# Will this change to a Trainium2 kernel pass its check?

The kernel runs 3 model parts in a row (gemma1b, dsv2, olmo1) on the 8 cores of one Trainium2 chip. It is written with Tile and Bass and kept as a source tree under src/, which a build step joins into one file. The check builds it, runs it in the instruction-level simulator with the race detector on, and compares the outputs with a reference. The source before the change passes.

## The change

~~~diff
--- a/src/dsv2/layer.py
+++ b/src/dsv2/layer.py
@@ -17,17 +17,13 @@
         freed[k] = s.dve.up(nc.vector.scalar_tensor_tensor(w[:, k, :], w[:, k, :], g(k), term, ALU.mult, ALU.add))
     else:
         freed[k] = s.dve.up(nc.vector.tensor_scalar(w[:, k, :], w[:, k, :], g(k), None, ALU.mult))
-def fold_kv(env, m, tiles):
+def folding(env, m, w, tiles):
     freed = {}
-    return (m.wkv, m.wtmp, env.c.gain), lambda s, i: [fold(env.nc, s, m, env.c, m.wkv, k, freed) for k in tiles(i)]
-def fold_q(env, m):
-    nc, freed = env.nc, {}
-    with env.lanes.section("dsv2.fold_q", [m.wq, m.wtmp, env.c.gain]) as s:
-        for k in range(G):
-            fold(nc, s, m, env.c, m.wq, k, freed)
+    return (w, m.wtmp, env.c.gain), lambda s, i: [fold(env.nc, s, m, env.c, w, k, freed) for k in tiles(i)]
+def pack_q(env, m):
     with env.lanes.section("dsv2.pack", [m.wq, m.wqr]) as s:
         q = m.wq[:, :G, :].rearrange("p k (h e) -> p k h e", h=2)[:, :, :, 128:192]
-        s.pool.up(nc.gpsimd.tensor_copy(m.wqr[:].rearrange("p k (h e) -> p k h e", h=2), q))
+        s.pool.up(env.nc.gpsimd.tensor_copy(m.wqr[:].rearrange("p k (h e) -> p k h e", h=2), q))
 def pack_kv(env, m):
     with env.lanes.section("dsv2.pack", [m.wkv, m.wkr]) as s:
         kv = m.wkv[:, :G, 512:576].unsqueeze(2).to_broadcast([128, G, 2, 64])
--- a/src/gemma1b/ffn.py
+++ b/src/gemma1b/ffn.py
@@ -29,10 +29,10 @@
         s.release(m.hall0, m.hall1, m.gate, m.up0, m.up1, m.act, *b[:3])
         out = ffn.in_halves(SPLIT, m.parta0, m.parta1)
         _lower(nc, s, m, b[3:7], range(TILES), m.hida, out, ready, 8 * FIRST, (SPLIT, m.parta0, m.parta1), lambda i: other[1](s, i))
-def lift_piece(env, m, first, last, banks=(0, 1, 2)):
+def lift_piece(env, m, first, last, banks=(0, 1, 2), other=((), None)):
     nc, lanes, b = env.nc, env.lanes, [env.banks[i] for i in banks]
-    with lanes.section("gemma.lift", [m.hallc, m.gate, m.up0, m.up1, m.act, m.hidb, *b[: min(3, last - first)]]) as s:
-        _lift(nc, s, m, b[0:3], TILES_ROWS[first:last], m.hidb, lambda k: m.hallc[:, :, k, :], 8 * (OWN - FIRST))
+    with lanes.section("gemma.lift", [m.hallc, m.gate, m.up0, m.up1, m.act, m.hidb, *b[: min(3, last - first)], *other[0]]) as s:
+        _lift(nc, s, m, b[0:3], TILES_ROWS[first:last], m.hidb, lambda k: m.hallc[:, :, k, :], 8 * (OWN - FIRST), between=other[1] and (lambda i: other[1](s, i)))
 def lower_piece(env, m, first, last):
     nc, lanes, b = env.nc, env.lanes, env.banks
     with lanes.section("gemma.lower", [m.hidb, (m.down0, m.down1)[first // SPLIT], (m.down0, m.down1)[(last - 1) // SPLIT], m.partb, *b[3 : 3 + min(3, last - first)]]) as s:
--- a/src/schedule.py
+++ b/src/schedule.py
@@ -93,7 +93,7 @@
     stream.run((down0, [more["w_kv"]], down1, [more["w_q"]], [more["w_lift"]]))
     d_ffn.prepare(env, d.gate0, d.gate1, d.up0)
     d_keys.prepare(env, d)
-    g_ffn.first(env, g, d_layer.fold_kv(env, d, lambda i: [i] if i < 5 else range(5, 9) if i == 8 else []))
+    g_ffn.first(env, g, d_layer.folding(env, d, d.wkv, lambda i: [i] if i < 5 else range(5, 9) if i == 8 else []))
 def dsv2_attention(env, d, g, o):
     nc, tc, stream = env.nc, env.tc, env.stream
     lifts = d_layer.lift_loads(env, d)
@@ -105,7 +105,8 @@
         more = d_layer.attention_loads(env, d)
         stream.batch(lifts[0])
         d_layer.pack_kv(env, d)
-        g_ffn.lift_piece(env, g, 0, 4)
+        g_ffn.lift_piece(env, g, 0, 4, other=d_layer.folding(env, d, d.wq, lambda i: ((0, 1), (2, 3), (4, 5), (6, 7, 8))[i]))
+        d_layer.pack_q(env, d)
         nc.scalar.preload_act_table_set(LOG_EXP)
         g_fold.run(env, g, False, d.y0a)
         r.gather(2, d.y0a[:, :FOLDED, :])
@@ -115,7 +116,6 @@
         stream.sent(env.lanes, [g.pause])
         stream.gate()
         stream.run((more["w_o"], *([load] for load in lifts[1:3])))
-        d_layer.fold_q(env, d)
         nc.scalar.preload_act_table_set(GELU)
         g_ffn.lift_piece(env, g, 4, 7, banks=(3, 4, 0))
         d_ffn.prepare(env, d.up1)
@@ -139,10 +139,10 @@
         r.scatter(1, d.part0[:])
         d_mix.products(env, d, 1)
         r.scatter(2, d.part1[:])
-        g_ffn.lower_piece(env, g, 0, 4)
+        g_ffn.lower_piece(env, g, 0, 3)
         d_attn_out.run(env, d, False)
         r.gather(3, d.h2a[:])
-        g_ffn.lower_piece(env, g, 4, 9)
+        g_ffn.lower_piece(env, g, 3, 9)
         r.scatter(6, g.partb[:])
         d_attn_out.run(env, d, True)
         r.gather(4, d.h2b0[:])
~~~

## Review

In src/schedule.py around the changed calls, in which order do the fold of d.wq, lift_piece, the loads and the lower_piece calls stand?

~~~text
$ cat -n src/schedule.py | sed -n '75,154p'
75	        setup.load_rest(nc, env.ins, env.c, t)
76	        g_mix.run(env, g)
77	        r.scatter(1, g.yhead0[:])
78	        r.scatter(2, g.yhead1[:])
79	        stream.sent(env.lanes)
80	        stream.gate()
81	        stream.run(([lifts[1]], [lifts[2]]))
82	        g_attn_out.run(env, g)
83	        r.gather(3, g.h20[:])
84	        r.gather(4, g.h21[:])
85	        r.gather(5, g.h2c[:])
86	        stream.sent(env.lanes, [g.pause, g.pause, g.pause])
87	        setup.fill_rest(nc, env.lanes, env.arena, env.c, t)
88	def gemma_ffn(env, g, d):
89	    stream = env.stream
90	    stream.gate()
91	    down0, down1 = g_layer.lower_loads(env, g)
92	    more = d_layer.attention_loads(env, d)
93	    stream.run((down0, [more["w_kv"]], down1, [more["w_q"]], [more["w_lift"]]))
94	    d_ffn.prepare(env, d.gate0, d.gate1, d.up0)
95	    d_keys.prepare(env, d)
96	    g_ffn.first(env, g, d_layer.fold_kv(env, d, lambda i: [i] if i < 5 else range(5, 9) if i == 8 else []))
97	def dsv2_attention(env, d, g, o):
98	    nc, tc, stream = env.nc, env.tc, env.stream
99	    lifts = d_layer.lift_loads(env, d)
100	    with Round(tc, [g.sumsa0[:], g.sumsa1[:], d.yall0[:], d.yall1[:], d.latall[:]]) as r:
101	        r.scatter(0, g.parta0[:])
102	        r.scatter(1, g.parta1[:])
103	        stream.sent(env.lanes)
104	        stream.gate()
105	        more = d_layer.attention_loads(env, d)
106	        stream.batch(lifts[0])
107	        d_layer.pack_kv(env, d)
108	        g_ffn.lift_piece(env, g, 0, 4)
109	        nc.scalar.preload_act_table_set(LOG_EXP)
110	        g_fold.run(env, g, False, d.y0a)
111	        r.gather(2, d.y0a[:, :FOLDED, :])
112	        r.gather(3, d.y0a[:, FOLDED:, :])
113	        d_latent.run(env, d)
114	        r.gather(4, d.lat[:])
115	        stream.sent(env.lanes, [g.pause])
116	        stream.gate()
117	        stream.run((more["w_o"], *([load] for load in lifts[1:3])))
118	        d_layer.fold_q(env, d)
119	        nc.scalar.preload_act_table_set(GELU)
120	        g_ffn.lift_piece(env, g, 4, 7, banks=(3, 4, 0))
121	        d_ffn.prepare(env, d.up1)
122	        d_ffn.prepare_lower(env, d)
123	        stream.run(([lifts[3]], d_layer.lower_loads(env, d)[0]))
124	        nc.scalar.preload_act_table_set(LOG_EXP)
125	        d_queries.squares(env, d)
126	        d_queries.products(env, d, 0)
127	        d_keys.rotary(env, d)
128	        d_queries.products(env, d, 1)
129	        d_queries.turn(env, d)
130	        d_keys.run(env, d)
131	    env.nc.gpsimd.tensor_copy(env.c.y0t[:, :, :OWN], d.y0a[:])
132	    d_scores.run(env, d)
133	def dsv2_out(env, d, g, o):
134	    stream = env.stream
135	    with Round(env.tc, [d.sumsx[:], d.sums0[:], d.sums1[:], d.hall2a[:], d.hall2b0[:], d.hall2b1[:], g.sumsb[:]]) as r:
136	        d_mix.start(env, d)
137	        r.scatter(0, d.partx[:])
138	        d_mix.products(env, d, 0)
139	        r.scatter(1, d.part0[:])
140	        d_mix.products(env, d, 1)
141	        r.scatter(2, d.part1[:])
142	        g_ffn.lower_piece(env, g, 0, 4)
143	        d_attn_out.run(env, d, False)
144	        r.gather(3, d.h2a[:])
145	        g_ffn.lower_piece(env, g, 4, 9)
146	        r.scatter(6, g.partb[:])
147	        d_attn_out.run(env, d, True)
148	        r.gather(4, d.h2b0[:])
149	        r.gather(5, d.h2b1[:])
150	        stream.sent(env.lanes, [g.pause, g.pause, g.pause])
151	        env.nc.scalar.preload_act_table_set(SILU)
152	        d_ffn.lift(env, d)
153	def dsv2_ffn(env, d, g, o):
154	    stream = env.stream
~~~

Lines 105 to 121 show pack_kv, then lift_piece 0 to 4, and fold_q only after stream.gate at 116; lower_piece stands at 142 and 145. In src/gemma1b/ffn.py, how do _lift and _lower handle ready, between, banks, and what does lower_piece assume about first and last?

~~~text
$ cat -n src/gemma1b/ffn.py | sed -n '1,60p'
1	from src.common import ffn
2	from src.common.consts import ACT
3	from src.gemma1b.config import FIRST, HIDDEN_TILES, LATE, OWN, SPLIT, TILES
4	TILES_ROWS = [(i, rows) for i, (_, rows) in enumerate(HIDDEN_TILES)]
5	AT = [at for at, _ in HIDDEN_TILES]
6	ROWS = [rows for _, rows in HIDDEN_TILES]
7	def _lift(nc, s, m, banks, tiles, hid, moving, columns, split=0, between=None):
8	    return ffn.lift(
9	        nc, s, banks, tiles, TILES,
10	        lambda i, k: m.gate[:, k, AT[i] : AT[i] + ROWS[i]],
11	        lambda i, k: m.up0[:, k, AT[i] : AT[i] + ROWS[i]] if k < LATE else m.up1[:, k - LATE, AT[i] : AT[i] + ROWS[i]],
12	        moving,
13	        ACT.Gelu_apprx_tanh, lambda i: m.act[:, i, :], lambda i: hid[: ROWS[i], i, :], columns, split, between=between,
14	    )
15	def _lower(nc, s, m, banks, outs, hid, out, ready, columns, halves=None, between=None):
16	    down = lambda n, k: m.down0[: ROWS[k], k, 128 * n : 128 * n + 128] if n < SPLIT else m.down1[: ROWS[k], k, 128 * (n - SPLIT) : 128 * (n - SPLIT) + 128]
17	    ffn.lower(
18	        nc, s, banks, outs, len(ROWS), down,
19	        lambda k: hid[: ROWS[k], k, :], ready,
20	        out, columns, lambda bank: bank.rearrange("p (c t) -> p c t", c=8), halves, between,
21	    )
22	def first(env, m, other):
23	    nc, b = env.nc, env.banks
24	    uses = [m.hall0, m.hall1, m.gate, m.up0, m.up1, m.down0, m.down1, m.act, m.hida, m.parta0, m.parta1, *b[:7], *other[0]]
25	    with env.lanes.section("gemma.ffn", uses) as s:
26	        s.warm()
27	        moving = lambda k: m.hall0[:, :, k, :] if k < SPLIT else m.hall1[:, :, k - SPLIT, :]
28	        ready = _lift(nc, s, m, b[0:6], TILES_ROWS, m.hida, moving, 8 * FIRST, SPLIT)
29	        s.release(m.hall0, m.hall1, m.gate, m.up0, m.up1, m.act, *b[:3])
30	        out = ffn.in_halves(SPLIT, m.parta0, m.parta1)
31	        _lower(nc, s, m, b[3:7], range(TILES), m.hida, out, ready, 8 * FIRST, (SPLIT, m.parta0, m.parta1), lambda i: other[1](s, i))
32	def lift_piece(env, m, first, last, banks=(0, 1, 2)):
33	    nc, lanes, b = env.nc, env.lanes, [env.banks[i] for i in banks]
34	    with lanes.section("gemma.lift", [m.hallc, m.gate, m.up0, m.up1, m.act, m.hidb, *b[: min(3, last - first)]]) as s:
35	        _lift(nc, s, m, b[0:3], TILES_ROWS[first:last], m.hidb, lambda k: m.hallc[:, :, k, :], 8 * (OWN - FIRST))
36	def lower_piece(env, m, first, last):
37	    nc, lanes, b = env.nc, env.lanes, env.banks
38	    with lanes.section("gemma.lower", [m.hidb, (m.down0, m.down1)[first // SPLIT], (m.down0, m.down1)[(last - 1) // SPLIT], m.partb, *b[3 : 3 + min(3, last - first)]]) as s:
39	        _lower(nc, s, m, b[3:6], range(first, last), m.hidb, lambda n: m.partb[:, :, n, :], (), 8 * (OWN - FIRST))
~~~

ffn.py lines 36 to 39 show lower_piece lists down0 or down1 by first // SPLIT and (last - 1) // SPLIT and lists min(3, last - first) banks from bank 3 on. How do ffn.lift and ffn.lower in src/common/ffn.py call between and wait on banks, and does DVE or Activation work inside depend on it?

~~~text
$ cat -n src/common/ffn.py | sed -n '1,75p'
1	from src.common.consts import ALU
2	def lift(nc, s, banks, tiles, depth, gate, up, moving, act_fn, act, hidden, columns, split=0, between=None):
3	    pe, sc, dve = s.pe, s.act, s.dve
4	    ring, counts, fulls = 3 if split else len(banks), [], {}
5	    def products(bank, at, w, m, ks):
6	        for k in ks:
7	            last = nc.tensor.matmul(bank[: w(m, k).shape[-1], at : at + columns], w(m, k), moving(k), start=k == 0, stop=k == depth - 1)
8	        return last
9	    if split:
10	        for ks in (range(split), range(split, depth)):
11	            for i, (m, _) in enumerate(tiles[:ring]):
12	                products(banks[2 * i], 0, gate, m, ks)
13	                last = products(banks[2 * i + 1], 0, up, m, ks)
14	                if ks[-1] == depth - 1:
15	                    fulls[i] = pe.up(last)
16	    for i, (m, rows) in enumerate(tiles):
17	        wide = split and i < ring
18	        bank, second = (banks[2 * i], banks[2 * i + 1]) if wide else (banks[i % ring],) * 2
19	        at = 0 if wide else 256
20	        if not wide:
21	            if i >= ring:
22	                nc.tensor.wait_ge(dve.sem, counts[i - ring])
23	            products(bank, 0, gate, m, range(depth))
24	            fulls[i] = pe.up(products(bank, 256, up, m, range(depth)))
25	        if between:
26	            between(i)
27	        nc.scalar.wait_ge(pe.sem, fulls[i])
28	        if i >= ring:
29	            nc.scalar.wait_ge(dve.sem, counts[i - ring])
30	        lit = sc.up(nc.scalar.activation(act(i % ring)[:rows, :columns], bank[:rows, :columns], act_fn))
31	        nc.vector.wait_ge(sc.sem, lit)
32	        counts.append(dve.up(nc.vector.tensor_tensor(hidden(m), act(i % ring)[:rows, :columns], second[:rows, at : at + columns], ALU.mult)))
33	        if i + ring >= len(tiles) and (not split or len(tiles) <= ring):
34	            s.free(dve, counts[-1], bank, *[second] * bool(wide))
35	    return counts
36	def lower(nc, s, banks, outs, depth, down, hidden, ready, out, columns, view, halves=None, between=None, beside=None):
37	    pe, sc, dve = s.pe, s.act, s.dve
38	    ring, freed, last_of = len(banks), [], {}
39	    def product(i, n, k):
40	        last = nc.tensor.matmul(banks[i % ring][:, :columns], down(n, k), hidden(k), start=k == 0, stop=k == depth - 1)
41	        full = pe.up(last) if k == depth - 1 else None
42	        if beside:
43	            next(beside, None)
44	        return full
45	    early = outs[: ring - 1] if ready else ()
46	    for i, n in enumerate(early):
47	        for k in range(depth - 1):
48	            if i == 0:
49	                nc.tensor.wait_ge(dve.sem, ready[min(max(k, 2), depth - 2)])
50	            product(i, n, k)
51	    for i, n in enumerate(outs):
52	        if i >= ring:
53	            line, count = freed[i - ring]
54	            nc.tensor.wait_ge(line.sem, count)
55	        if i == 0 and ready:
56	            nc.tensor.wait_ge(dve.sem, ready[depth - 1])
57	        for k in range(depth - 1 if i < len(early) else 0, depth):
58	            full = product(i, n, k)
59	        bank = banks[i % ring]
60	        if i % 2:
61	            nc.vector.wait_ge(pe.sem, full)
62	            freed.append((dve, dve.up(nc.vector.tensor_copy(out(n), view(bank[:, :columns])))))
63	        else:
64	            nc.scalar.wait_ge(pe.sem, full)
65	            freed.append((sc, sc.up(nc.scalar.copy(out(n), view(bank[:, :columns])))))
66	        last_of[freed[-1][0]] = freed[-1][1]
67	        if halves and n in (halves[0] - 1, outs[-1]):
68	            for line, count in last_of.items():
69	                s.free(line, count, halves[1] if n < halves[0] else halves[2])
70	        if between:
71	            between(i)
72	    for _ in beside or ():
73	        pass
74	def in_halves(split, first, second):
75	    return lambda n: first[:, :, n, :] if n < split else second[:, :, n - split, :]
~~~

common/ffn.py lines 25 to 33 answer: between(i) runs before the waits of Activation and DVE for tile i, and counts hold the values dve.up returns. In src/dsv2/layer.py, which engines does fold use, what do freed and wtmp wait on, and which tiles do attention_loads and lift_loads load?

~~~text
$ cat -n src/dsv2/layer.py | sed -n '1,75p'
1	from src.common.consts import ACT, ALU, gain
2	from src.common.stream import pieces
3	from src.dsv2.config import GEMMA_TILES as G, TILES
4	def rows(env, name):
5	    return env.ins["dsv2_" + name].rearrange("(k p) n -> p k n", p=128)
6	def attention_loads(env, m):
7	    loads = {name: (w, rows(env, name)) for w, name in ((m.wkv, "w_kv"), (m.wq, "w_q"), (m.lift, "w_lift"))}
8	    loads["w_o"] = pieces(m.wo, rows(env, "w_o"), (1,))
9	    return loads
10	def fold(nc, s, m, c, w, k, freed):
11	    g = lambda k: gain(c, "dsv2_g_a")[:, k : k + 1]
12	    if k + G < TILES:
13	        term = m.wtmp[:, k % 2, : w.shape[2]]
14	        if k - 2 in freed:
15	            nc.scalar.wait_ge(s.dve.sem, freed[k - 2])
16	        nc.vector.wait_ge(s.act.sem, s.act.up(nc.scalar.activation(term, w[:, k + G, :], ACT.Copy, scale=g(k + G))))
17	        freed[k] = s.dve.up(nc.vector.scalar_tensor_tensor(w[:, k, :], w[:, k, :], g(k), term, ALU.mult, ALU.add))
18	    else:
19	        freed[k] = s.dve.up(nc.vector.tensor_scalar(w[:, k, :], w[:, k, :], g(k), None, ALU.mult))
20	def fold_kv(env, m, tiles):
21	    freed = {}
22	    return (m.wkv, m.wtmp, env.c.gain), lambda s, i: [fold(env.nc, s, m, env.c, m.wkv, k, freed) for k in tiles(i)]
23	def fold_q(env, m):
24	    nc, freed = env.nc, {}
25	    with env.lanes.section("dsv2.fold_q", [m.wq, m.wtmp, env.c.gain]) as s:
26	        for k in range(G):
27	            fold(nc, s, m, env.c, m.wq, k, freed)
28	    with env.lanes.section("dsv2.pack", [m.wq, m.wqr]) as s:
29	        q = m.wq[:, :G, :].rearrange("p k (h e) -> p k h e", h=2)[:, :, :, 128:192]
30	        s.pool.up(nc.gpsimd.tensor_copy(m.wqr[:].rearrange("p k (h e) -> p k h e", h=2), q))
31	def pack_kv(env, m):
32	    with env.lanes.section("dsv2.pack", [m.wkv, m.wkr]) as s:
33	        kv = m.wkv[:, :G, 512:576].unsqueeze(2).to_broadcast([128, G, 2, 64])
34	        s.pool.up(env.nc.gpsimd.tensor_copy(m.wkr[:].rearrange("p k (r e) -> p k r e", r=2), kv))
35	def lift_loads(env, m):
36	    out = []
37	    for name, tensors in (("w_gate", (m.gate0, m.gate1)), ("w_up", (m.up0, m.up1))):
38	        for i, t in enumerate(tensors):
39	            out.append((t, rows(env, name)[:, 8 * i : 8 * i + 8, :], t[:, : 8 * 684].rearrange("p (k n) -> p k n", k=8)))
40	    return out
41	def lower_loads(env, m):
42	    out = []
43	    for i, t in enumerate((m.down0, m.down1)):
44	        down = env.ins["dsv2_w_down"][:, 1024 * i : 1024 * i + 1024]
45	        out.append([(t, down[:640, :].rearrange("(k p) n -> p k n", p=128), t[:, :5, :]), (t, down[640:, :], t[:44, 5, :])])
46	    return out
~~~

layer.py lines 10 to 19 show that a fold with k + G < TILES puts a Copy on Activation, a wait and a write to w on DVE, with wtmp in two halves guarded by freed; 41 to 46 load other tiles. Where are wq, wqr, wtmp, wkr, hallc and hidb placed and used across the whole of src?

~~~text
$ grep -rnE '\b(wq|wqr|wtmp|wkr|hallc|hidb|w_q)\b' src
src/olmo1/layer.py:9:        "qkv": [(m.wq, rows("w_q")), (m.wk, rows("w_k")), (m.wv, rows("w_v"))],
src/olmo1/plan.py:5:    "wq": (W + 96000, [128, 16, 256], BF16),
src/olmo1/token.py:5:    uses = [m.hall, m.wq, m.wk, m.wv, m.qk, m.turned, m.qr, m.vt, m.prod, c.turn64, c.gain, *b[:3]]
src/olmo1/token.py:8:        for i, w in enumerate((m.wq, m.wk, m.wv)):
src/gemma1b/queries.py:6:    uses = [m.xgq, m.sqq, m.wq, m.qprod, m.qraw, m.qsq, m.qt, m.rq, c.ones, c.gain, c.eps, c.csq, b[6], b[1], b[3]]
src/gemma1b/queries.py:12:                last = nc.tensor.matmul(bank[:, :Q], m.wq[:, k, 128 * part : 128 * part + 128], m.xgq[:, k, :], start=k == 0, stop=k == TILES - 1)
src/gemma1b/layer.py:6:    return (m.wk, runs("w_k")), (m.wq, runs("w_q")), (m.wv, runs("w_v")), (m.wo, rows(env, "w_o"))
src/gemma1b/plan.py:5:    "wq": (W + 9216, [128, 9, 256], BF16),
src/gemma1b/plan.py:54:    "hallc": (A + 37408, [128, 8, 9, 16], BF16),
src/gemma1b/plan.py:57:    "hidb": (A + 52096, [128, 7, 128], BF16),
src/gemma1b/ffn.py:34:    with lanes.section("gemma.lift", [m.hallc, m.gate, m.up0, m.up1, m.act, m.hidb, *b[: min(3, last - first)]]) as s:
src/gemma1b/ffn.py:35:        _lift(nc, s, m, b[0:3], TILES_ROWS[first:last], m.hidb, lambda k: m.hallc[:, :, k, :], 8 * (OWN - FIRST))
src/gemma1b/ffn.py:38:    with lanes.section("gemma.lower", [m.hidb, (m.down0, m.down1)[first // SPLIT], (m.down0, m.down1)[(last - 1) // SPLIT], m.partb, *b[3 : 3 + min(3, last - first)]]) as s:
src/gemma1b/ffn.py:39:        _lower(nc, s, m, b[3:6], range(first, last), m.hidb, lambda n: m.partb[:, :, n, :], (), 8 * (OWN - FIRST))
src/schedule.py:52:    wk, wq, wv, wo = g_layer.attention_loads(env, g)
src/schedule.py:58:    stream.run(([rows[0]], setup.own_angles(env.ins, t, pid), [rows[1]], [wv], [wq], setup.query_angles(env.ins, env.c, t, pid)))
src/schedule.py:60:    with Round(tc, [g.kvall[:], g.ysums0[:], g.ysums1[:], g.hall0[:], g.hall1[:], g.hallc[:]]) as r:
src/schedule.py:93:    stream.run((down0, [more["w_kv"]], down1, [more["w_q"]], [more["w_lift"]]))
src/dsv2/latent.py:7:    uses = [m.y0a, m.sq, m.rs, m.wkv, m.wkr, m.lat, m.latg, m.lsq, m.lrs, c.ones, c.gain, c.eps, b[5], b[6], b[7]]
src/dsv2/latent.py:14:                w = m.wkv[:, k, 128 * n : 128 * n + 128] if n < L else m.wkr[:, k, :]
src/dsv2/queries.py:8:    with env.lanes.section("dsv2.queries", [y, m.wq, m.wqr, *b[:3]]) as s:
src/dsv2/queries.py:12:                w = m.wqr[:, k, :] if n == 2 else m.wq[:, k, 192 * n : 192 * n + 128]
src/dsv2/layer.py:7:    loads = {name: (w, rows(env, name)) for w, name in ((m.wkv, "w_kv"), (m.wq, "w_q"), (m.lift, "w_lift"))}
src/dsv2/layer.py:13:        term = m.wtmp[:, k % 2, : w.shape[2]]
src/dsv2/layer.py:22:    return (m.wkv, m.wtmp, env.c.gain), lambda s, i: [fold(env.nc, s, m, env.c, m.wkv, k, freed) for k in tiles(i)]
src/dsv2/layer.py:25:    with env.lanes.section("dsv2.fold_q", [m.wq, m.wtmp, env.c.gain]) as s:
src/dsv2/layer.py:27:            fold(nc, s, m, env.c, m.wq, k, freed)
src/dsv2/layer.py:28:    with env.lanes.section("dsv2.pack", [m.wq, m.wqr]) as s:
src/dsv2/layer.py:29:        q = m.wq[:, :G, :].rearrange("p k (h e) -> p k h e", h=2)[:, :, :, 128:192]
src/dsv2/layer.py:30:        s.pool.up(nc.gpsimd.tensor_copy(m.wqr[:].rearrange("p k (h e) -> p k h e", h=2), q))
src/dsv2/layer.py:32:    with env.lanes.section("dsv2.pack", [m.wkv, m.wkr]) as s:
src/dsv2/layer.py:34:        s.pool.up(env.nc.gpsimd.tensor_copy(m.wkr[:].rearrange("p k (r e) -> p k r e", r=2), kv))
src/dsv2/plan.py:4:    "wq": (W + 87744, [128, 16, 384], BF16),
src/dsv2/plan.py:5:    "wqr": (W + 100032, [128, 9, 128], BF16),
src/dsv2/plan.py:14:    "wkr": (A + 25152, [128, 9, 128], BF16),
src/dsv2/plan.py:15:    "wtmp": (A + 39712, [128, 2, 576], F32),
src/dsv2/plan.py:64:    "hidb": (A, [128, 6, 208], BF16),
src/dsv2/ffn.py:65:    with env.lanes.section("dsv2.lift", [m.hb0, m.hb1, m.gate0, m.gate1, m.up0, m.up1, m.act, m.hidb, *banks]) as s:
src/dsv2/ffn.py:67:            nc.vector.wait_ge(s.dve.sem, s.dve.up(nc.vector.memset(m.hidb[:, 5, :], 0.0)))
src/dsv2/ffn.py:68:        _lift(nc, s, m, banks, TILES_ROWS[first:last], m.hidb, lambda k: (m.hb0, m.hb1)[k // SPLIT][:, k % SPLIT, :], 8 * (OWN - FIRST), split)
(42 lines in all)
~~~

The layer.py lines do not show how a section waits. Which file in the whole of src holds Lanes, section, release, free, up, gate, sent and the memory arena?

~~~text
$ grep -rnE '^class |def (section|release|free|up|gate|sent|run|batch|scatter|gather|warm|at|place|wait)\b' src
src/olmo1/mix.py:4:def run(env, m):
src/olmo1/output.py:20:def place(every):
src/olmo1/cache.py:4:def run(env, m, chunk):
src/olmo1/token.py:3:def run(env, m):
src/gemma1b/mix.py:4:def run(env, m):
src/gemma1b/queries.py:4:def run(env, m):
src/gemma1b/output.py:11:def place(every):
src/gemma1b/fold.py:4:def run(env, m, second, out):
src/gemma1b/scores.py:4:def run(env, m):
src/gemma1b/attn_out.py:4:def run(env, m):
src/gemma1b/keys.py:5:def run(env, m, t):
src/schedule.py:36:def run(tc, ins, outs, stack):
src/common/arena.py:5:class Arena:
src/common/stream.py:1:class Stream:
src/common/stream.py:7:    def sent(self, lanes, pause=()):
src/common/stream.py:15:    def gate(self):
src/common/stream.py:17:    def batch(self, *loads, queue=None):
src/common/stream.py:29:    def run(self, batches):
src/common/order.py:2:class Line:
src/common/order.py:5:    def up(self, ins):
src/common/order.py:9:class Section:
src/common/order.py:19:    def free(self, line, count, *tensors):
src/common/order.py:22:    def release(self, *tensors):
src/common/order.py:26:    def warm(self):
src/common/order.py:35:class Lanes:
src/common/order.py:40:    def section(self, name, uses):
src/common/setup.py:23:def place(nc, arena):
src/common/env.py:5:class Env:
src/common/exchange.py:4:class Round:
src/common/exchange.py:16:    def gather(self, i, mine, pattern="R p n t -> S p R n t"):
src/common/exchange.py:18:    def scatter(self, i, mine, pattern="R p S n t -> S p R n t"):
src/dsv2/latent.py:5:def run(env, m):
src/dsv2/scores.py:3:def run(env, m):
src/dsv2/attn_out.py:5:def run(env, m, second):
src/dsv2/keys.py:21:def run(env, m):
src/build.py:43:class Module:
src/build.py:181:    def place(name):
~~~

The two searches show dsv2 wq at W + 87744, wqr at W + 100032, wtmp at A + 39712 in src/dsv2/plan.py, hallc at A + 37408 and hidb at A + 52096 in src/gemma1b/plan.py. The hazards are wtmp against neighbours living during lift_piece, wqr written earlier, waits on banks, semaphore counts, and down0 use split at 3. Which dsv2 tiles overlap these bytes?

~~~text
$ cat -n src/dsv2/plan.py | sed -n '1,75p'
1	from src.common.arena import BF16, CONST, F32, WEIGHT as W, WORK as A
2	TABLE = {
3	    "wkv": (W + 69312, [128, 16, 576], BF16),
4	    "wq": (W + 87744, [128, 16, 384], BF16),
5	    "wqr": (W + 100032, [128, 9, 128], BF16),
6	    "lift": (W + 104128, [128, 4, 512], BF16),
7	    "wo": (W + 108224, [128, 2, 2048], BF16),
8	    "gate0": (W + 116480, [128, 5568], BF16),
9	    "gate1": (W + 127616, [128, 5568], BF16),
10	    "up0": (W, [128, 5568], BF16),
11	    "up1": (W + 11136, [128, 5568], BF16),
12	    "down0": (W + 22272, [128, 6, 1024], BF16),
13	    "down1": (W + 34560, [128, 6, 1024], BF16),
14	    "wkr": (A + 25152, [128, 9, 128], BF16),
15	    "wtmp": (A + 39712, [128, 2, 576], F32),
16	    "y0a": (CONST + 5536, [128, 9, 32], BF16),
17	    "yall0": (W + 138752, [128, 8, 5, 32], BF16),
18	    "yall1": (W + 141312, [128, 8, 4, 32], BF16),
19	    "sqall": (W + 143360, [128, 9, 256], BF16),
20	    "rsq": (A + 53952, [128, 2], F32),
21	    "xga": (A + 13280, [128, 16, 6], F32),
22	    "xgb": (A + 13664, [128, 16, 26], F32),
23	    "sq": (A + 15328, [128, 9, 32], BF16),
24	    "sqa": (A + 15328, [128, 16, 6], BF16),
25	    "sqb": (A + 15520, [128, 16, 26], BF16),
26	    "lv": (A + 13280, [128, 4, 256], BF16),
27	    "rs": (A + 17376, [128, 32], F32),
28	    "lat": (A + 17504, [128, 5, 32], BF16),
29	    "latg": (A + 17824, [128, 4, 32], F32),
30	    "lsq": (A + 18336, [128, 4, 32], BF16),
31	    "lrs": (A + 18592, [128, 32], F32),
32	    "mixa": (A + 18720, [128, 2, 48], BF16),
33	    "mixb": (A + 18912, [128, 2, 208], BF16),
34	    "latall": (A + 29920, [128, 8, 5, 32], BF16),
35	    "q": (A + 32480, [128, 3, 256], BF16),
36	    "kn": (A + 34016, [128, 2, 256], BF16),
37	    "kr": (A + 16352, [128, 2, 256], BF16),
38	    "v": (A + 36064, [128, 2, 256], BF16),
39	    "t": (A + 47008, [128, 2, 256], F32),
40	    "kt": (A + 20736, [128, 2, 256], F32),
41	    "sm": (W + 146944, [128, 4, 256], F32),
42	    "st": (A + 53888, [128, 16], F32),
43	    "p": (W + 138752, [128, 4, 256], BF16),
44	    "inv": (W + 140800, [128, 2, 256], F32),
45	    "pt": (W + 144896, [128, 2, 2, 256], BF16),
46	    "partx": (A + 37088, [128, 8, 16, 6], BF16),
47	    "part0": (A + 38624, [128, 8, 8, 26], BF16),
48	    "part1": (A + 41952, [128, 8, 8, 26], BF16),
49	    "sumsx": (A + 22848, [128, 8, 16, 6], BF16),
50	    "sums0": (A + 24384, [128, 8, 8, 26], BF16),
51	    "sums1": (A + 27712, [128, 8, 8, 26], BF16),
52	    "x1": (A + 32480, [128, 16, 32], F32),
53	    "h2a": (A + 16352, [128, 16, 6], BF16),
54	    "h2b0": (A + 16544, [128, 8, 26], BF16),
55	    "h2b1": (A + 16960, [128, 8, 26], BF16),
56	    "hall2a": (A + 3328, [128, 8, 16, 6], BF16),
57	    "hall2b0": (A + 4864, [128, 8, 8, 26], BF16),
58	    "hall2b1": (A + 8192, [128, 8, 8, 26], BF16),
59	    "ha": (A + 17504, [128, 16, 48], BF16),
60	    "hb0": (A + 37088, [128, 8, 208], BF16),
61	    "hb1": (A + 40416, [128, 8, 208], BF16),
62	    "act": (A + 34560, [128, 3, 208], F32),
63	    "hida": (A + 19744, [128, 6, 48], BF16),
64	    "hidb": (A, [128, 6, 208], BF16),
65	    "parta": (A + 23232, [128, 8, 16, 6], BF16),
66	    "sumsa": (A + 24768, [128, 8, 16, 6], BF16),
67	    "partb0": (A + 37920, [128, 8, 8, 26], BF16),
68	    "partb1": (A + 41248, [128, 8, 8, 26], BF16),
69	    "sumsb0": (A + 44576, [128, 8, 8, 26], BF16),
70	    "sumsb1": (A + 47904, [128, 8, 8, 26], BF16),
71	    "y1t": (A + 51232, [128, 16, 32], BF16),
72	    "nat0": (A + 23232, [128, 1024], BF16),
73	    "nat1": (A + 20736, [128, 1024], BF16),
74	}
~~~

Which gemma tiles, with offset, size and dtype, lie over A + 39712 and over W + 87744 to W + 102336?

~~~text
$ cat -n src/gemma1b/plan.py | sed -n '1,75p'
1	from src.common.arena import BF16, CONST, F32, WEIGHT as W, WORK as A
2	TABLE = {
3	    "wk": (W, [128, 9, 256], BF16),
4	    "wv": (W + 4608, [128, 9, 256], BF16),
5	    "wq": (W + 9216, [128, 9, 256], BF16),
6	    "wo": (W + 13824, [128, 2, 1152], BF16),
7	    "gate": (W + 22080, [128, 9, 864], BF16),
8	    "up0": (W + 37632, [128, 7, 864], BF16),
9	    "up1": (W + 49728, [128, 2, 864], BF16),
10	    "down0": (W + 53184, [128, 7, 640], BF16),
11	    "down1": (W + 62144, [128, 7, 512], BF16),
12	    "xo": (A, [128, 1152], BF16),
13	    "xt": (A + 2304, [128, 9, 48], F32),
14	    "sq": (A + 4032, [128, 9, 48], BF16),
15	    "xg": (A + 4896, [128, 9, 48], F32),
16	    "rs": (A + 49600, [128, 48], F32),
17	    "kprod": (A + 6624, [128, 4, 48], F32),
18	    "ksq": (A + 7392, [128, 2, 48], BF16),
19	    "krs": (A + 7584, [128, 48], F32),
20	    "kvo": (A + 7776, [128, 4, 48], BF16),
21	    "kvall": (A + 8160, [128, 8, 4, 48], BF16),
22	    "xgo": (A + 11232, [128, 9, 48], BF16),
23	    "xq": (W + 69312, [128, 2, 1152], BF16),
24	    "sqq": (W + 73920, [128, 9, 192], BF16),
25	    "xgq": (A + 20544, [128, 9, 192], BF16),
26	    "vt": (A + 47008, [128, 2, 384], BF16),
27	    "v": (A + 43168, [128, 3, 256], BF16),
28	    "qprod": (A + 15168, [128, 4, 192], F32),
29	    "qsq": (A + 18240, [128, 2, 192], BF16),
30	    "rq": (A + 19008, [128, 2], F32),
31	    "rs2": (A + 19072, [128, 48], F32),
32	    "pause": (W + 79744, [128, 1024], BF16),
33	    "qt": (A + 19776, [128, 2, 192], BF16),
34	    "sm": (A + 20544, [128, 2, 384], F32),
35	    "p": (A + 23616, [128, 2, 384], BF16),
36	    "inv": (A + 25152, [128, 192], F32),
37	    "qraw": (A + 25920, [128, 2, 192], F32),
38	    "kraw": (A + 27456, [128, 2, 48], F32),
39	    "pt": (A + 28224, [128, 3, 192], BF16),
40	    "st": (A + 29376, [128, 16], F32),
41	    "mix": (A + 29440, [128, 2, 192], BF16),
42	    "yhead0": (A + 15168, [128, 8, 5, 24], BF16),
43	    "yhead1": (A + 17088, [128, 8, 4, 24], BF16),
44	    "ysums0": (A + 49792, [128, 8, 5, 24], BF16),
45	    "ysums1": (A + 51712, [128, 8, 4, 24], BF16),
46	    "t": (A + 30208, [128, 9, 48], F32),
47	    "h20": (A + 31936, [128, 5, 32], BF16),
48	    "h21": (A + 32256, [128, 4, 32], BF16),
49	    "h2c": (A + 32512, [128, 9, 16], BF16),
50	    "x1": (A + 45280, [128, 9, 32], F32),
51	    "x1b": (CONST + 1920, [128, 9, 16], F32),
52	    "hall0": (A + 32800, [128, 8, 5, 32], BF16),
53	    "hall1": (A + 35360, [128, 8, 4, 32], BF16),
54	    "hallc": (A + 37408, [128, 8, 9, 16], BF16),
55	    "act": (A, [128, 3, 256], F32),
56	    "hida": (A + 3072, [128, 7, 256], BF16),
57	    "hidb": (A + 52096, [128, 7, 128], BF16),
58	    "parta0": (A + 6912, [128, 8, 5, 32], BF16),
59	    "parta1": (A + 9472, [128, 8, 4, 32], BF16),
60	    "partb": (A, [128, 8, 9, 16], BF16),
61	    "sumsa0": (A + 20544, [128, 8, 5, 32], BF16),
62	    "sumsa1": (A + 23104, [128, 8, 4, 32], BF16),
63	    "sumsb": (A + 49792, [128, 8, 9, 16], BF16),
64	    "fold": (A + 11520, [128, 9, 32], F32),
65	    "fsq": (A + 12672, [128, 9, 32], BF16),
66	    "nat": (A + 20736, [128, 1152], BF16),
67	}
~~~

plan.py gives wtmp A + 39712 to 44320, hallc A + 37408 to 39712, so one ends where the other begins. The definitions found put Line, Section and Lanes in src/common/order.py. How does a section wait for its tiles there, and what do free, release, up and warm record?

~~~text
$ cat -n src/common/order.py | sed -n '1,80p'
1	ENGINES = ("pe", "act", "dve", "pool")
2	class Line:
3	    def __init__(self, sem):
4	        self.sem, self.n = sem, 0
5	    def up(self, ins):
6	        ins.then_inc(self.sem, 1)
7	        self.n += 1
8	        return self.n
9	class Section:
10	    def __init__(self, tc, name, sems, uses):
11	        self.tc, self.name, self.uses, self.done = tc, name, list(uses), {}
12	        self.lines = {e: Line(sems[e]) for e in ENGINES}
13	        self.early = set()
14	    def __enter__(self):
15	        self.pe, self.act, self.dve, self.pool = (self.lines[e] for e in ENGINES)
16	        self.ctx = self.tc.tile_critical(name=self.name, done=self.done)
17	        self.ctx.__enter__()
18	        return self
19	    def free(self, line, count, *tensors):
20	        self.done.setdefault((line.sem, count), []).extend(t[:] for t in tensors)
21	        self.early |= {id(t) for t in tensors}
22	    def release(self, *tensors):
23	        for line in self.lines.values():
24	            if line.n:
25	                self.free(line, line.n, *tensors)
26	    def warm(self):
27	        self.pool.up(self.tc.nc.gpsimd.nop())
28	    def __exit__(self, *exc):
29	        if exc[0] is None:
30	            last = [t[:] for t in self.uses if id(t) not in self.early]
31	            for line in self.lines.values():
32	                if line.n:
33	                    self.done.setdefault((line.sem, line.n), []).extend(last)
34	        return self.ctx.__exit__(*exc)
35	class Lanes:
36	    RING = 4
37	    def __init__(self, tc):
38	        self.tc, self.turn = tc, 0
39	        self.sets = [{e: tc.alloc_semaphore(f"lane_{e}{i}") for e in ENGINES} for i in range(self.RING)]
40	    def section(self, name, uses):
41	        sems = self.sets[self.turn % self.RING]
42	        self.turn += 1
43	        return Section(self.tc, name, sems, uses)
~~~

The definitions found put Stream in src/common/stream.py. On which queue do the loads of w_q and of lifts run, what do gate, sent and batch wait for, and which engine is blocked by them?

~~~text
$ cat -n src/common/stream.py | sed -n '1,60p'
1	class Stream:
2	    DEPTH = 8
3	    def __init__(self, tc):
4	        self.tc, self.turn = tc, 0
5	        self.sems = [tc.alloc_semaphore(f"stream{i}") for i in range(self.DEPTH)]
6	        self.left, self.ticks, self.need = tc.alloc_semaphore("left"), 0, 0
7	    def sent(self, lanes, pause=()):
8	        with lanes.section("sent", list(pause[:1])) as s:
9	            s.pool.up(self.tc.nc.gpsimd.nop())
10	            for t in pause:
11	                self.tc.nc.gpsimd.wait_ge(s.pool.sem, s.pool.n)
12	                s.pool.up(self.tc.nc.gpsimd.memset(t[:], 0.0))
13	            self.tc.nc.gpsimd.nop().then_inc(self.left, 1)
14	        self.ticks += 1
15	    def gate(self):
16	        self.need = self.ticks
17	    def batch(self, *loads, queue=None):
18	        queue = queue or self.tc.nc.sync
19	        sem = self.sems[self.turn % self.DEPTH]
20	        loads = list(loads)
21	        tensors = list({id(load[0]): load[0] for load in loads}.values())
22	        with self.tc.tile_critical(name=f"load{self.turn}", done={(sem, 16 * len(loads)): [t[:] for t in tensors]}):
23	            if self.need:
24	                queue.wait_ge(self.left, self.need)
25	                self.need = 0
26	            for tensor, source, *dst in loads:
27	                queue.dma_start(dst[0] if dst else tensor[:], source).then_inc(sem, 16)
28	        self.turn += 1
29	    def run(self, batches):
30	        for loads in batches:
31	            self.batch(*loads)
32	def pieces(tensor, source, cuts, dst=None):
33	    dst = tensor[:] if dst is None else dst
34	    edges = [0, *cuts, source.shape[1]]
35	    return [(tensor, source[:, a:z, :], dst[:, a:z, :]) for a, z in zip(edges, edges[1:])]
~~~

ffn.py uses SPLIT, FIRST, OWN, HIDDEN_TILES, and layer.py uses GEMMA_TILES as G; none was printed with its value. The values in the config files decide down0 or down1 and the bounds of the tuples of folded tiles.

~~~text
$ grep -rnE '^(FIRST|OWN|SPLIT|TILES|LATE|HIDDEN_TILES|GEMMA_TILES|HIDDEN|FOLDED|Q|L|G)\b.*=' src
src/gemma1b/config.py:3:OWN = 48
src/gemma1b/config.py:4:SPLIT = 5
src/gemma1b/config.py:5:FIRST = 32
src/gemma1b/config.py:6:LATE = 7
src/gemma1b/config.py:7:HIDDEN = 864
src/gemma1b/config.py:8:HIDDEN_TILES = [(m * 128, min(128, HIDDEN - m * 128)) for m in range(7)]
src/dsv2/config.py:2:SPLIT = 8
src/dsv2/config.py:3:FOLDED = 5
src/dsv2/config.py:4:GEMMA_TILES = 9
src/dsv2/config.py:8:HIDDEN, HIDDEN_ROWS = 684, [128] * 5 + [44]
src/dsv2/config.py:9:FIRST = 6
~~~

The grep gave SPLIT 5 in gemma1b/config.py and GEMMA_TILES 9. For the sync queue at w_q, schedule.py lines 88 to 93 and stream.py 22 to 25 help. Does the changed kernel pass?

## Verdict

1. The change moves the wq fold from its own section into lift_piece(0, 4), packs wqr earlier, and splits lower_piece at 3.
2. Memory: wtmp, A + 39712, starts where hallc, A + 37408 + 8*9*16*2 bytes, ends. wqr, W + 100032, starts where wq, W + 87744 + 16*384*2, ends, and ends at 102336, below lift at 104128. The memory hazard is closed for these neighbours.
3. Waits inside lift_piece: layer.py 14 to 17 orders Activation and DVE over the halves of wtmp, with one freed dictionary. common/ffn.py 25 to 32 runs between first and stores the returned DVE counts, so added increments shift no wait. PE for tile 3 waits for counts[0], behind folds 0 and 1, which need no PE. No cycle appears. The tuples cover tiles 0 to 8.
4. Completion: wq, wtmp and gain are listed, so order.py 28 to 33 ties them to final counts; pack_q and queries wait through Tile.
5. Queues: w_q is sent at schedule.py 93, behind the gate of line 90 and the tick of line 86, before the lift. Pool waits in pack_q for local work.
6. Lower split: SPLIT 5 lists down0 for 0 to 2, both for 3 to 8; banks 3 to 5 match.
7. The weightiest risk, a blocked Pool or Activation, likely does not fire. Activation table switching is open but small, since fold_kv already runs Copy in gemma.ffn.

Forecast: passes.

## The check

~~~text
tile_stack_gemma1b_dsv2_olmo1.py: 48 modules, 1892 lines
Relative error of output 0 in the simulator: 4.981e-03
Relative error of output 1 in the simulator: 6.575e-03
Relative error of output 2 in the simulator: 7.441e-03
1 passed
~~~

## What the pass rests on

The check passed with three relative errors between 4.981e-03 and 7.441e-03. The safety likely rests most on the wait at lines 14 and 15 of fold, which keeps Activation off a half of wtmp until DVE has read it. Where does lib define RaceCondition?

~~~text
$ grep -rnE 'RaceCondition|happens.before|vector.clock' lib/concourse
(library or docs, not printed)
~~~

How do fold and folding stand in src/dsv2/layer.py now, and does the condition on freed occur once in these lines?

~~~text
$ cat -n src/dsv2/layer.py | sed -n '8,30p'
8	    loads["w_o"] = pieces(m.wo, rows(env, "w_o"), (1,))
9	    return loads
10	def fold(nc, s, m, c, w, k, freed):
11	    g = lambda k: gain(c, "dsv2_g_a")[:, k : k + 1]
12	    if k + G < TILES:
13	        term = m.wtmp[:, k % 2, : w.shape[2]]
14	        if k - 2 in freed:
15	            nc.scalar.wait_ge(s.dve.sem, freed[k - 2])
16	        nc.vector.wait_ge(s.act.sem, s.act.up(nc.scalar.activation(term, w[:, k + G, :], ACT.Copy, scale=g(k + G))))
17	        freed[k] = s.dve.up(nc.vector.scalar_tensor_tensor(w[:, k, :], w[:, k, :], g(k), term, ALU.mult, ALU.add))
18	    else:
19	        freed[k] = s.dve.up(nc.vector.tensor_scalar(w[:, k, :], w[:, k, :], g(k), None, ALU.mult))
20	def folding(env, m, w, tiles):
21	    freed = {}
22	    return (w, m.wtmp, env.c.gain), lambda s, i: [fold(env.nc, s, m, env.c, w, k, freed) for k in tiles(i)]
23	def pack_q(env, m):
24	    with env.lanes.section("dsv2.pack", [m.wq, m.wqr]) as s:
25	        q = m.wq[:, :G, :].rearrange("p k (h e) -> p k h e", h=2)[:, :, :, 128:192]
26	        s.pool.up(env.nc.gpsimd.tensor_copy(m.wqr[:].rearrange("p k (h e) -> p k h e", h=2), q))
27	def pack_kv(env, m):
28	    with env.lanes.section("dsv2.pack", [m.wkv, m.wkr]) as s:
29	        kv = m.wkv[:, :G, 512:576].unsqueeze(2).to_broadcast([128, G, 2, 64])
30	        s.pool.up(env.nc.gpsimd.tensor_copy(m.wkr[:].rearrange("p k (r e) -> p k r e", r=2), kv))
~~~

The search pointed to lib/concourse/race_detector.pyi, whose line 41 declares RaceCondition, and layer.py line 14 holds the condition on freed, once in the lines shown. How are accesses judged in race_detector.pyi?

~~~text
$ cat -n lib/concourse/race_detector.pyi | sed -n '60,139p'
(library or docs, not printed)
~~~

layer.py line 14 is the condition that guards the halves of wtmp. Does the kernel fail when that wait is taken away for wq, with fold of wkv untouched?

The wait at layer.py lines 14 and 15 keeps Activation from writing a half of wtmp for tile k before DVE has read that half for tile k - 2. The moved fold keeps it across the calls of between by one freed dictionary. In common/ffn.py, Activation waits for DVE at line 29 when i is 3, after between(3), so tiles 2 to 6 of wq likely have no other such order. Without the wait, Activation at tile 2 should race with the DVE read of tile 0.

~~~diff
--- a/src/dsv2/layer.py
+++ b/src/dsv2/layer.py
@@ -11,7 +11,7 @@
     g = lambda k: gain(c, "dsv2_g_a")[:, k : k + 1]
     if k + G < TILES:
         term = m.wtmp[:, k % 2, : w.shape[2]]
-        if k - 2 in freed:
+        if k - 2 in freed and w is not m.wq:
             nc.scalar.wait_ge(s.dve.sem, freed[k - 2])
         nc.vector.wait_ge(s.act.sem, s.act.up(nc.scalar.activation(term, w[:, k + G, :], ACT.Copy, scale=g(k + G))))
         freed[k] = s.dve.up(nc.vector.scalar_tensor_tensor(w[:, k, :], w[:, k, :], g(k), term, ALU.mult, ALU.add))
~~~

The build should succeed and the simulator should stop with a RaceCondition on dsv2_wtmp: an Activation write for a later tile of wq and a DVE read of scalar_tensor_tensor, inside the section gemma.lift.

~~~text
tile_stack_gemma1b_dsv2_olmo1.py: 48 modules, 1892 lines
E   concourse.bass_interp.WorkerRaceCondition: Worker process crashed during simulation: 1 (exit code 1), 2 (exit code 1), 3 (exit code 1), 4 (exit code 1), 5 (exit code 1), 6 (exit code 1), 7 (exit code 1), 8 (exit code 1)
E   Worker 1 raised bass_rust.RaceCondition: Single-core race (core 0)
E   WRITE(timed_kernel/dsv2_wtmp_187) without proper synchronization with prior op READ(timed_kernel/dsv2_wtmp_187) which is DVE instruction #102, but this WRITE is only synchronized with DVE instructions through #101.
E   Prior Instruction I-1290 : DVE TensorScalarPtr wait:S[DMAHOSTGEN0_88]>=32 out=[dt.bfloat16@timed_kernel/dsv2_wq_176_set:[[6144, 128], [1, 384]]] in=[dt.bfloat16@timed_kernel/dsv2_wq_176_set:[[6144, 128], [1, 384]], dt.float32@timed_kernel/const_gain_99_set+40:[[94, 128], [1, 1]], dt.float32@timed_kernel/dsv2_wtmp_187_set:[[1152, 128], [1, 384]]] op0=AluOpType.mult reverse0=False op1=AluOpType.add reverse1=False apply_transpose=False is_tensor_scalar_addr=False is_scalar_tensor_tensor=True is_tensor_tensor_scan=False negate_second_output=False  update:S[lane_dve3]++1 layer=timed_kernel
E   Current Instruction I-1316 : ACT Activation out=[dt.float32@timed_kernel/dsv2_wtmp_187_set:[[1152, 128], [1, 384]]] in=[dt.bfloat16@timed_kernel/dsv2_wq_176_set+4224:[[6144, 128], [1, 384]], 0, dt.float32@timed_kernel/const_gain_99_set+51:[[94, 128], [1, 1]], 0] func=ActivationFunctionType.Copy  update:S[lane_act3]++1 layer=timed_kernel
E   Prior READ AP: PhysicalAccessPattern(ap=[[1152, 128], [1, 384]], offset=0, dtype=dt.float32, dynamic_ap_info=None, memref='timed_kernel/dsv2_wtmp_187', memsetref='timed_kernel/dsv2_wtmp_187_set', shape_register=None, bass_ap=None)
E   Current WRITE AP: PhysicalAccessPattern(ap=[[1152, 128], [1, 384]], offset=0, dtype=dt.float32, dynamic_ap_info=None, memref='timed_kernel/dsv2_wtmp_187', memsetref='timed_kernel/dsv2_wtmp_187_set', shape_register=None, bass_ap=None)
E   Shadow view of prior READ:870
E   Shadow view of current WRITE:870
E   Prior Instruction Traceback:
E     File "test_sim_stack_gemma1b_dsv2_olmo1.py", line 1161, in test_tile_stack_gemma1b_dsv2_olmo1
E       _rtest()
E     File "test_sim_stack_gemma1b_dsv2_olmo1.py", line 867, in test_tile_stack_gemma1b_dsv2_olmo1
E       _ret = tile_stack_gemma1b_dsv2_olmo1_kernel(tc, ins, outs)
E     File "src/main.py:17, in tile_stack_gemma1b_dsv2_olmo1_kernel
E       schedule__run(tc, {name: ap for name, ap in ins.items()}, outs, stack)
E     File "src/schedule.py:46, in schedule__run
E       schedule__dsv2_attention(env, d, g, o)
E     File "src/schedule.py:108, in schedule__dsv2_attention
E       gemma1b_ffn__lift_piece(env, g, 0, 4, other=dsv2_layer__folding(env, d, d.wq, lambda i: ((0, 1), (2, 3), (4, 5), (6, 7, 8))[i]))
E     File "src/gemma1b/ffn.py:35, in gemma1b_ffn__lift_piece
E       gemma1b_ffn___lift(nc, s, m, b[0:3], gemma1b_ffn__TILES_ROWS[first:last], m.hidb, lambda k: m.hallc[:, :, k, :], 8 * (gemma1b_config__OWN - gemma1b_config__FIRST), between=other[1] and (lambda i: other[1](s, i)))
E     File "src/gemma1b/ffn.py:8, in gemma1b_ffn___lift
E       return common_ffn__lift(
E     File "src/common/ffn.py:26, in common_ffn__lift
E       between(i)
E     File "src/gemma1b/ffn.py:35, in <lambda>
E       gemma1b_ffn___lift(nc, s, m, b[0:3], gemma1b_ffn__TILES_ROWS[first:last], m.hidb, lambda k: m.hallc[:, :, k, :], 8 * (gemma1b_config__OWN - gemma1b_config__FIRST), between=other[1] and (lambda i: other[1](s, i)))
E     File "src/dsv2/layer.py:22, in <lambda>
E       return (w, m.wtmp, env.c.gain), lambda s, i: [dsv2_layer__fold(env.nc, s, m, env.c, w, k, freed) for k in tiles(i)]
E     File "src/dsv2/layer.py:17, in dsv2_layer__fold
E       freed[k] = s.dve.up(nc.vector.scalar_tensor_tensor(w[:, k, :], w[:, k, :], g(k), term, common_consts__ALU.mult, common_consts__ALU.add))
E   Current Instruction Traceback:
E     File "test_sim_stack_gemma1b_dsv2_olmo1.py", line 1161, in test_tile_stack_gemma1b_dsv2_olmo1
E       _rtest()
E     File "test_sim_stack_gemma1b_dsv2_olmo1.py", line 867, in test_tile_stack_gemma1b_dsv2_olmo1
E       _ret = tile_stack_gemma1b_dsv2_olmo1_kernel(tc, ins, outs)
E     File "src/main.py:17, in tile_stack_gemma1b_dsv2_olmo1_kernel
E       schedule__run(tc, {name: ap for name, ap in ins.items()}, outs, stack)
E     File "src/schedule.py:46, in schedule__run
...
E     File "src/dsv2/layer.py:16, in dsv2_layer__fold
E       nc.vector.wait_ge(s.act.sem, s.act.up(nc.scalar.activation(term, w[:, k + dsv2_config__GEMMA_TILES, :], common_consts__ACT.Copy, scale=g(k + dsv2_config__GEMMA_TILES))))
E   caused by RuntimeError: in instruction I-1316: OpDebugInfo(OpDebugInfoData { op_name: None, tensorizer_id: None, filename: Some("tile_stack_gemma1b_dsv2_olmo1.py"), lineno: Some(532), bass_funcname: Some("dsv2_layer__fold"), kernel_name: Some("test_tile_stack_gemma1b_dsv2_olmo1:timed_kernel"), 
E   (The other workers' errors are in this exception's `raised`, and on stderr.)
1 failed
~~~

## Why

The moved fold of wq alternates, for the tiles that use wtmp, between its two halves, chosen by k % 2 in src/dsv2/layer.py. From tile 2 on, Activation waits for the DVE count in freed[k - 2] before it rewrites a half; folding keeps one freed dictionary across the calls of between in gemma.lift. The changed kernel passed. With that wait removed for wq alone, the simulator raised RaceCondition on dsv2_wtmp: the Activation write for tile 2 was not ordered after the DVE read for tile 0. The runs do not isolate the earlier pack of wqr on Pool, the shifted semaphore sets or the split of lower_piece at 3. In these runs, the wq fold held where Activation waited for DVE's count from two tiles earlier, and raced where that wait was missing.

Read before the verdict: src/schedule.py:75-154, src/gemma1b/ffn.py:1-60, src/common/ffn.py:1-75, src/dsv2/layer.py:1-75, src/dsv2/plan.py:1-75, src/gemma1b/plan.py:1-75, src/common/order.py:1-80, src/common/stream.py:1-60.
